# Will this change to a Trainium2 kernel pass its check?

The kernel runs 3 model parts in a row (retnet, t5enc, opt) on the 8 cores of one Trainium2 chip. It is written with Tile and Bass and kept as a source tree under src/, which a build step joins into one file. The check builds it, runs it in the instruction-level simulator with the race detector on, and compares the outputs with a reference. The source before the change passes.

## The change

~~~diff
--- a/src/opt/steps.py
+++ b/src/opt/steps.py
@@ -7,7 +7,6 @@
 from src.opt.outproj import out_proj
 from src.opt.qkv import qkv
 from src.opt.sums import combine
-SEMAPHORES = READERS + 39 + 6
 def store(s, c, n, arrived):
     dst = s.output.out[c * P : (c + 1) * P, :].rearrange("t (b q i f) -> t i q b f", b=2, q=CORES // 2, i=2)[:, n]
     src = s.h[c][:].rearrange("p s (q b) i f -> p (s q) b i f", b=2)[:, :, :, n]
@@ -34,14 +33,17 @@
     for c in range(CHUNKS):
         for n, arrived in enumerate(sums[c][0]):
             store(s, c, n, arrived)
+def open_block(s):
+    s.block = s.exchange.open(s.received(), sems=READERS + 45, stream="opt", readers=READERS)
 def run_plan(s):
-    s.net = Net(s.plan, s.exchange.block)
+    s.net = Net(s.plan, s.block)
     make_plan(s)
     s.plan.trace(s.tc)
-    s.exchange.block.settle()
+    s.block.settle()
 STEPS = {
     "tiles": lambda s: s.allocate(), "consts": state.constants, "late_consts": state.late_constants,
     "vectors": loads.load_vectors, **{f"w_{key}": lambda s, key=key: s.w[key, 0].load_now() for key in "qkvo"}, "columns": state.turn_vectors,
+    "open": open_block, "close": lambda s: s.exchange.close(),
     "table": lambda s: s.nc.scalar.preload_act_table_set("natural_log_exp_and_others"),
     "n": norm.normalize, "t": norm.turn_first, "plan": run_plan,
 }
--- a/src/schedule.py
+++ b/src/schedule.py
@@ -1,18 +1,17 @@
 from src.common.steps import run
 from src.opt import steps as opt
-from src.opt.config import READERS
 from src.retnet import steps as retnet
 from src.t5enc import steps as t5enc
-from src.t5enc.down import late_rows
 RETNET_TO_T5ENC = (
     ("retnet", "hold"), ("t5enc", "load_attention"), ("retnet", "D1 D2 D3 D4 E5 close"),
     ("t5enc", "gains x0 x1 x2 r0 k0,0 q0,0 k1,0 q1,0 x3"), ("retnet", "S0 S1 S2 S3"), ("t5enc", "x4 x5"),
     ("retnet", "S4 S5"), ("t5enc", "load_out load_ffn r1 k0,1 open_first"),
 )
 T5ENC_TO_OPT = (
-    ("opt", "tiles consts"), ("program", "open_rows"), ("opt", "vectors w_q w_k table columns0 columns1"),
-    ("t5enc", "D0 D1 D2 hold"), ("opt", "w_v w_o n0"), ("t5enc", "D3"), ("opt", "t0 n1"), ("t5enc", "D4"), ("opt", "t1 n2"),
-    ("t5enc", "D5,0,2 D5,1,2"), ("opt", "t2 late_consts"),
+    ("opt", "tiles vectors"), ("t5enc", t5enc.LAST), ("opt", "w_q w_k table columns0 columns1"),
+    ("t5enc", "D0 D1 D2 hold_rows"), ("opt", "w_v w_o consts n0"), ("t5enc", "close"), ("opt", "open"),
+    ("t5enc", "D3"), ("opt", "t0 n1"), ("t5enc", "D4"), ("opt", "t1 n2"), ("t5enc", "D5,0,2 D5,1,2"),
+    ("opt", "t2 late_consts"),
 )
 ORDER = (
     ("retnet", "begin"), ("retnet", retnet.ATTENTION), ("retnet", retnet.FFN),
@@ -20,17 +19,10 @@
     *RETNET_TO_T5ENC,
     ("t5enc", t5enc.ATTENTION), ("t5enc", t5enc.FFN),
     *T5ENC_TO_OPT,
-    ("opt", "plan"), ("program", "close"),
+    ("opt", "plan close"),
 )
-def open_rows(layers):
-    t5, opt_layers = layers["t5enc"], layers["opt"]
-    outs = [*t5.next.tiles, *late_rows(t5), *opt_layers.received()]
-    opt_layers.exchange.open(outs, sems=opt.SEMAPHORES + 7, stream="rows", readers=READERS)
 def trace(layers):
-    steps = {
-        "retnet": retnet.STEPS, "t5enc": t5enc.STEPS, "opt": opt.STEPS,
-        "program": {"open_rows": open_rows, "close": lambda layers: layers["opt"].exchange.close()},
-    }
+    steps = {"retnet": retnet.STEPS, "t5enc": t5enc.STEPS, "opt": opt.STEPS}
     for name, order in ORDER:
-        run(layers.get(name, layers), order, steps[name])
+        run(layers[name], order, steps[name])
 
--- a/src/t5enc/down.py
+++ b/src/t5enc/down.py
@@ -29,10 +29,10 @@
             nc.vector.tensor_copy(landing[:, 0, :], own[:]).then_inc(copied, 1)
     if landing is None:
         k.own_rows = own
-        k.next.give(k.exchange.block, tt)
+        k.next.give(k.rows_block, tt)
         k.output.store(tt, k.next.landing(tt))
     else:
-        k.exchange.block.to_rank0(landing, own[:])
+        k.rows_block.to_rank0(landing, own[:])
         k.output.store(tt, landing[:], 2 * q0, 2 * q1)
 def late_rows(k):
     block = [P, CORES, OWN]
--- a/src/t5enc/ffn.py
+++ b/src/t5enc/ffn.py
@@ -24,5 +24,5 @@
     nc.vector.tensor_tensor(out=us[:], in0=k.gu[half, j, "u"].ps[:], in1=R, op=ALU.mult)
     hid = k.tile("hid", [P, HALF])
     nc.vector.tensor_tensor(out=hid[:], in0=us[:], in1=ge[:], op=ALU.mult)
-    k.exchange.block.gather((k.hidall[half][j][:], hid[:]))
+    k.hidden_rows = k.hidden_block.gather((k.hidall[half][j][:], hid[:]))
 
--- a/src/t5enc/steps.py
+++ b/src/t5enc/steps.py
@@ -4,7 +4,7 @@
 from src.common.steps import Fillers
 from src.t5enc import attention, ffn, loads, outproj, qkv, start
 from src.t5enc.config import FT, HALF, PAIRS, T, TT
-from src.t5enc.down import down
+from src.t5enc.down import down, late_rows
 from src.t5enc.plan import PLACES, SETS
 ATTENTION = """
 addk1,1 addv0 addv1 addv2 addv3 addv4 addv5 addq0,1
@@ -18,9 +18,9 @@
 open_second gate0,0,1 load_down up0,0,1 gate0,1,1 up0,1,1 spread0,4 hid0,0 hid0,1
 o1,0,0 o1,0,1 X1,0 o1,1,0 o1,1,1 X1,1 gate0,2,0 up0,2,0 ss1,4 close
 open_hidden gate0,2,1 up0,2,1 hid0,2 gate0,3 up0,3 hid0,3 gate0,4 up0,4 hid0,4
-gate1,0 chain1,7 up1,0 spread1,4 hid1,0
-gate1,1 up1,1 hid1,1 gate1,2 up1,2 hid1,2 gate1,3 up1,3 hid1,3 gate1,4 up1,4 hid1,4 close
+gate1,0 chain1,7 up1,0 spread1,4 hid1,0 gate1,1 up1,1 hid1,1 gate1,2 up1,2 hid1,2 gate1,3 up1,3 hid1,3 close
 """
+LAST = "open_rows gate1,4 up1,4 hid1,4 hold_hidden"
 class T5Encoder(Layer):
     def __init__(self, program):
         super().__init__(program, "t5enc", 1, PLACES, SETS)
@@ -45,14 +45,16 @@
     k.hidall = [[k.tile(name, [P, CORES, HALF], slot=j) for name, j in half] for half in places]
     k.x1all.append(k.tile("x1all1", [P, 2, CORES, HALF]))
     k.ssall.append(k.tile("ssall1", [CORES, 2, HALF]))
-    k.exchange.open([*k.hidall[0][:2], k.x1all[1], k.ssall[1]], sems=5)
+    k.hidden_block = k.exchange.open([*k.hidall[0][:2], k.x1all[1], k.ssall[1]], sems=5)
 def open_hidden(k):
-    k.exchange.open(k.hidall[0][2:] + k.hidall[1], sems=8, stream="hid")
+    k.hidden_block = k.exchange.open(k.hidall[0][2:] + k.hidall[1], sems=8, stream="hidden")
+def open_rows(k):
+    k.rows_block = k.exchange.open([*k.next.tiles, *late_rows(k)], sems=7, stream="rows")
 def now(k, chunks):
     for _, emit in chunks:
         emit()
 STEPS = {
-    "open_first": open_first, "open_second": open_second, "open_hidden": open_hidden,
+    "open_first": open_first, "open_second": open_second, "open_hidden": open_hidden, "open_rows": open_rows,
     "close": lambda k: k.exchange.close(),
     "tiles": start.start_tiles, "load_gains": loads.load_gains, "load_attention": loads.load_attention,
     "load_out": loads.load_output_weights, "load_ffn": loads.load_ffn, "last_up": loads.load_last_up, "load_down": loads.load_down,
@@ -68,6 +70,6 @@
     "mix": attention.mix, "o": outproj.project_mix, "X": outproj.finish_x1, "ss": outproj.square_sums,
     "chain": outproj.rstd_chain, "spread": outproj.rstd_spread,
     "gate": ffn.gate, "up": ffn.up, "hid": ffn.hidden, "D": down,
-    "hold": lambda k: k.stream.hold(k.next.arrival),
+    "hold_hidden": lambda k: k.stream.hold(k.hidden_rows), "hold_rows": lambda k: k.stream.hold(k.next.arrival),
 }
 
~~~

## Review

The diff splits the shared rows and opt block in two and keeps the hidden block by name; each is opened through exchange.open and shut through exchange.close. This look asks where those methods are defined, and which lines of src open, close, settle or hold a block or stream.

~~~text
$ grep -rnE 'def (open|close|settle|hold|gather|give|to_rank0|received|arrival)\b|exchange\.|\.hold\(|settle\(|SEMAPHORES|READERS' src
src/retnet/start.py:105:    block = L.exchange.open([L.xall], sems=1)
src/retnet/steps.py:32:    L.exchange.close()
src/retnet/steps.py:36:    L.mix_block = L.exchange.open([*L.mr, *L.x1r.values()], sems=NB + len(EARLY), stream="mix")
src/retnet/steps.py:41:    L.ffn_block = L.exchange.open([*later, *L.hr], sems=len(later) + NB + 1, stream="ffn")
src/retnet/steps.py:43:    L.rows_block = L.exchange.open(L.next.tiles, sems=NB + 1, stream="rows")
src/retnet/steps.py:44:def close(L):
src/retnet/steps.py:45:    L.exchange.close()
src/retnet/steps.py:59:    "hold": lambda L: L.stream.hold(L.hidden_rows),
src/schedule.py:3:from src.opt.config import READERS
src/schedule.py:28:    opt_layers.exchange.open(outs, sems=opt.SEMAPHORES + 7, stream="rows", readers=READERS)
src/schedule.py:32:        "program": {"open_rows": open_rows, "close": lambda layers: layers["opt"].exchange.close()},
src/common/handover.py:6:    def give(self, block, b, c0=0, c1=OWN):
src/common/stream.py:34:    def hold(self, *instructions):
src/common/exchange.py:29:    def settle(self):
src/common/exchange.py:35:    def gather(self, *pairs, sem=None, pattern=TO_ALL, tracked=False):
src/common/exchange.py:74:    def to_rank0(self, buf, src):
src/common/exchange.py:85:    def open(self, outs, sems, stream=None, readers=0):
src/common/exchange.py:94:    def close(self):
src/common/pe.py:16:    def open(self):
src/opt/config.py:11:READERS = 5
src/opt/state.py:46:    def received(self):
src/opt/steps.py:4:from src.opt.config import CHUNKS, LAYERS, READERS, WINDOWS
src/opt/steps.py:10:SEMAPHORES = READERS + 39 + 6
src/opt/steps.py:38:    s.net = Net(s.plan, s.exchange.block)
src/opt/steps.py:41:    s.exchange.block.settle()
src/opt/net.py:21:    def gather(self, name, pairs, deps, times):
src/t5enc/down.py:32:        k.next.give(k.exchange.block, tt)
src/t5enc/down.py:35:        k.exchange.block.to_rank0(landing, own[:])
src/t5enc/steps.py:41:    k.exchange.open([*k.mixall, k.x1all[0], k.ssall[0]], sems=7)
src/t5enc/steps.py:48:    k.exchange.open([*k.hidall[0][:2], k.x1all[1], k.ssall[1]], sems=5)
src/t5enc/steps.py:50:    k.exchange.open(k.hidall[0][2:] + k.hidall[1], sems=8, stream="hid")
src/t5enc/steps.py:56:    "close": lambda k: k.exchange.close(),
src/t5enc/steps.py:71:    "hold": lambda k: k.stream.hold(k.next.arrival),
src/t5enc/outproj.py:23:    k.exchange.block.gather((k.x1all[half][:, m, :, :], own))
src/t5enc/outproj.py:33:    k.exchange.block.gather((every, own[:].rearrange("p c t -> p (c t)")), pattern=ROWS_TO_ALL)
src/t5enc/attention.py:75:    k.exchange.block.gather((k.mixall[half][:, pair], own))
src/t5enc/ffn.py:27:    k.exchange.block.gather((k.hidall[half][j][:], hid[:]))
~~~

The grep pointed to src/common/exchange.py for open (line 85), close (94), settle (29), gather (35) and to_rank0 (74). This look asks how a block takes its semaphores, what a stream name and readers do, which block close ends, and what self.block then is.

~~~text
$ cat -n src/common/exchange.py | sed -n '1,80p'
1	from concourse import bass
2	from src.common.hw import CORES, ENG, GROUPS
3	from src.common.routes import ANY, SHARE, SWAP, address, engines_to
4	RING = 64
5	TO_ALL = "R p f -> S p R f"
6	ROWS_TO_ALL = "R p f -> S (R p) f"
7	def rows(ap):
8	    names = " ".join("abcdef"[: len(ap.shape) - 1])
9	    return ap if len(ap.shape) == 2 else ap.rearrange(f"p {names} -> p ({names})")
10	def slots(ap):
11	    names = " ".join("abcdef"[: len(ap.shape) - 2])
12	    return ap if len(ap.shape) == 3 else ap.rearrange(f"p r {names} -> p r ({names})")
13	class Block:
14	    def __init__(self, tc, cc, sems, readers):
15	        self.tc, self.cc = tc, cc
16	        self.readers, self.free = sems[:readers], sems[readers:]
17	        self.reading, self.sends = {}, 0
18	    def take(self):
19	        return self.free.pop(0)
20	    def _reader(self, count):
21	        if not self.readers:
22	            return None
23	        sem = self.readers[self.sends % len(self.readers)]
24	        self.sends += 1
25	        if sem in self.reading:
26	            self.cc.wait_inc(sem, self.reading[sem], block_collective=True)
27	        self.reading[sem] = count
28	        return sem
29	    def settle(self):
30	        for sem, count in self.reading.items():
31	            self.cc.wait_inc(sem, count, block_collective=True)
32	        self.reading = {}
33	    def wait_entry(self, tiles):
34	        self.cc.wait_entry_barrier(synchronizes=[t[:] for t in tiles])
35	    def gather(self, *pairs, sem=None, pattern=TO_ALL, tracked=False):
36	        sem = self.take() if sem is None else sem
37	        count = 0
38	        for dst, src in pairs:
39	            read = None if tracked else self._reader(self.tc.nc.gpsimd.remote_dma_broadcast_local_sem_inc)
40	            count += self.cc.remote_dma_broadcast_einops(dst, src, remote_sem=sem, local_sem=read, repeat=pattern)
41	        return self.cc.wait_inc(sem, count, acquire=[dst for dst, _ in pairs])
42	    def arrive(self, sem, masks, tiles):
43	        return self.cc.wait_inc(sem, sum(mask.bit_count() for mask in masks), acquire=tiles)
44	    def send(self, transfers, read=None):
45	        if read is None:
46	            read = self._reader(sum(mask.bit_count() for *_, mask in transfers(0)))
47	        for arm in self.tc.SwitchCoreId([ENG.Pool], n=128):
48	            self._send_from(arm, transfers(arm.logical % CORES), read)
49	    def _send_from(self, arm, transfers, read):
50	        fused = []
51	        for x, src, dst, sem, mask in transfers:
52	            to = address(arm, x)
53	            there = bass.Dst(dst, rid=to.rid, pnc=to.pnc, write_sem=sem.sem)
54	            fused.append(bass.RemoteDMATransfer(srcs=[bass.Src(src)], dsts=[there], dma_engine_mask=mask))
55	        if fused:
56	            self.cc.remote_dma_fused(fused, local_sem=read)
57	    def has_read(self, sem, masks, sources):
58	        self.cc.wait_inc(sem, sum(mask.bit_count() for mask in masks), acquire_for_writing=sources)
59	    def pair(self, dst, src, sem):
60	        self.send(lambda rank: [(1, src, dst, sem, ANY)])
61	        return self.arrive(sem, [ANY], [dst])
62	    def share(self, buf, src, sem):
63	        self.send(lambda rank: [(x, src, buf[:, 0, rank // 2], sem, mask) for x, mask in SHARE.items()])
64	        return self.arrive(sem, SHARE.values(), [buf[:, 0]])
65	    def forward(self, buf, sem):
66	        halves = [buf[:, side].rearrange("p q f -> p (q f)") for side in range(2)]
67	        self.send(lambda rank: [(1, halves[0], halves[1], sem, ANY)])
68	        return self.arrive(sem, [ANY], [buf[:, 1]])
69	    def scatter(self, buf, src, part, sem, read):
70	        pairs = lambda rank, x: (src[:, (rank ^ x) // 2, part], buf[:, x // 2 - 1, part])
71	        self.send(lambda rank: [(x, *pairs(rank, x), sem, mask) for x, mask in SWAP.items()], read=read)
72	        self.has_read(read, SWAP.values(), [src[:, :, part]])
73	        return self.arrive(sem, SWAP.values(), [buf[:, :, part]])
74	    def to_rank0(self, buf, src):
75	        sem = self.take()
76	        for arm in self.tc.SwitchCoreId([ENG.Pool], n=128):
77	            if rank := arm.logical % CORES:
78	                self._send_from(arm, [(rank, src, buf[:, rank], sem, engines_to(rank))], None)
79	            else:
80	                others = range(1, CORES)
~~~

Block.take pops from free, which holds sems after readers; with no readers, _reader gives None and gather passes local_sem None. The end of to_rank0, open and close was beyond that range. This look asks what open and close do in order, and what a stream adds.

~~~text
$ cat -n src/common/exchange.py | sed -n '80,112p'
80	                others = range(1, CORES)
81	                self.arrive(sem, [engines_to(x) for x in others], [buf[:, x] for x in others])
82	class Exchange:
83	    def __init__(self, tc):
84	        self.tc, self.guard, self.block, self.begun = tc, None, None, False
85	    def open(self, outs, sems, stream=None, readers=0):
86	        assert self.guard is None, "close the block before"
87	        asked = sems if self.begun else RING
88	        self.begun = True
89	        self.guard = self.tc.collective(
90	            replica_groups=GROUPS, shared_outs=[t[:] for t in outs], sems=asked, stream=stream)
91	        cc = self.guard.__enter__()
92	        self.block = Block(self.tc, cc, list(cc.sems[asked - sems :]), readers)
93	        return self.block
94	    def close(self):
95	        self.guard.__exit__(None, None, None)
96	        self.guard = None
~~~

Apart from exchange.py, the first grep pointed to src/common/stream.py line 34 for hold, which the diff now calls with k.hidden_rows and k.next.arrival. This look asks which instructions hold delays, and until when the held ones are applied.

~~~text
$ cat -n src/common/stream.py | sed -n '1,75p'
1	from contextlib import contextmanager
2	from typing import NamedTuple
3	from src.common.order import after_all
4	LANES = {"bulk": 12, "paced": 3}
5	LANDED = 16
6	class Load(NamedTuple):
7	    name: str
8	    tile: object
9	    out: object
10	    src: object
11	    queue: str = "sync"
12	class Batch:
13	    def __init__(self, stream, lane, done):
14	        self.stream, self.lane, self.done = stream, lane, done
15	        self.counts, self.landed = {}, {}
16	    def issue(self, load):
17	        queue = getattr(self.stream.nc, load.queue)
18	        sem = self.stream.next_semaphore(self.lane)
19	        count = self.counts.get(sem, 0)
20	        if count:
21	            queue.wait_ge(sem, count)
22	        queue.dma_start(out=load.out, in_=load.src).then_inc(sem, LANDED)
23	        self.counts[sem] = count + LANDED
24	        self.landed[load.name] = sem, self.counts[sem]
25	        self.done.setdefault(self.landed[load.name], []).extend([] if load.tile is None else [load.tile])
26	    def wait(self, engine, name):
27	        engine.wait_ge(*self.landed[name])
28	class Stream:
29	    def __init__(self, tc):
30	        self.tc, self.nc = tc, tc.nc
31	        self.rings = {lane: [tc.alloc_semaphore(f"{lane}{i}") for i in range(n)] for lane, n in LANES.items()}
32	        self.turns = dict.fromkeys(LANES, 0)
33	        self.held = []
34	    def hold(self, *instructions):
35	        self.held += instructions
36	    def next_semaphore(self, lane):
37	        ring, turn = self.rings[lane], self.turns[lane]
38	        self.turns[lane] += 1
39	        return ring[turn % len(ring)]
40	    @contextmanager
41	    def section(self, name, done=None, lane="bulk"):
42	        done = {} if done is None else done
43	        with self.tc.tile_critical(name=name, done=done) as marker:
44	            batch = Batch(self, lane, done)
45	            batch.marker = marker
46	            yield batch
47	    def load(self, *loads, lane="bulk", after=()):
48	        with self.section(f"load_{loads[0].name}", lane=lane) as batch:
49	            for one in loads:
50	                batch.issue(one)
51	        after_all(self.tc, batch.marker, [*after, *self.held], "the load is held back for the exchanges beside it")
52	        self.held = []
53	        return batch.marker
~~~

The two reads answered: open asserts that the guard is empty, then enters tc.collective with shared_outs, sems and stream; close exits it. Stream.hold only adds instructions that the next load waits behind. This look asks where tc.collective defines its stream, its semaphores and its exit.

~~~text
$ grep -rnE 'def collective|shared_outs|stream: *(str|Optional)|stream=|entry_barrier|class .*Collective|local_sem' lib/concourse
(library or docs, not printed)
~~~

The grep pointed to lib/concourse/tile_rust.pyi at lines 672, 695 and 828. This look asks how the block's entry barrier, its outs, its stream and its exit are ordered, and how a semaphore ring is reused.

~~~text
$ cat -n lib/concourse/tile_rust.pyi | sed -n '770,849p'
(library or docs, not printed)
~~~

Lines 770 to 849 did not show a collective block's entry or exit; among other things they say that a strict barrier does not wait out sends with local_sem. The same grep also pointed to lines 672 and 695 of that file. This look asks how slots, streams and exits are described there.

~~~text
$ cat -n lib/concourse/tile_rust.pyi | sed -n '640,718p'
(library or docs, not printed)
~~~

Those lines did not show a block's entry; they state that a manual dependency does not wait out sends with local_sem. The diff's outs, sems and stream are still unexplained. This look asks what the docs say of shared_outs, a block's entry, its semaphores and its stream.

~~~text
$ grep -rnE 'shared_outs|wait_entry_barrier|collective\(|stream=|64 sem|wait_inc|acquire_for_writing|block_collective' docs
(library or docs, not printed)
~~~

The docs grep pointed to docs/trainium-docs/programming-models/02-tile.md, lines 328 and 329, for rules on counting waits and the next collective, and line 87 on remote writes. This look asks what those rules require of entry, streams, exits and reused semaphores.

~~~text
$ cat -n docs/trainium-docs/programming-models/02-tile.md | sed -n '318,350p'
(library or docs, not printed)
~~~

Line 329 requires each count wait before the next collective of the same groups and stream, or on the same semaphore. After the change hidden_block and rows_block are used past their close. Line 319 named concourse/tile.py; this look asks how its collective context hands out, reuses and ends semaphores.

~~~text
$ grep -rnE 'class TileCollectiveContext|take_collective_slots|collective_wait_slots|self\._(closed|exited|entered|open|active)|same (semaphore|`*stream)|def (__exit__|wait_inc|wait_entry_barrier|collective)\b|[^_]stream\b.*(key|group|barrier|entry)' lib/concourse/tile.py
(library or docs, not printed)
~~~

The grep pointed to lib/concourse/tile.py: the collective context from line 603, wait_inc at 727, slot retention at 794 to 796, ring places at 1518 and take_collective_slots at 2115. This look asks when wait_inc is legal after another block opened, and what protects a held or reused semaphore.

~~~text
$ cat -n lib/concourse/tile.py | sed -n '727,806p'
(library or docs, not printed)
~~~

Lines 727 to 806 answered in part: a count wait may be traced behind its block's close, within limits set by later collectives. The diff moves opt's tiles and vectors ahead, consts behind columns0 and columns1. Starting from received at src/opt/state.py line 46, this look asks what allocate, constants and turn_vectors touch.

~~~text
$ cat -n src/opt/state.py | sed -n '1,80p'
1	from collections import defaultdict
2	from src.common.consts import fill_above
3	from src.common.handover import HandOver
4	from src.common.hw import CORES, D, F32, KT, OWN, P
5	from src.common.pe import vector_columns
6	from src.common.planner import Plan
7	from src.common.program import Layer
8	from src.opt.config import CHUNKS, EPS, HT, LAYERS, LOAD_SLACK, MASKED, OWN_NORMS, SLOW_LOADS, T, VECTORS
9	from src.opt.loads import Matrix
10	from src.opt.plan import PLACES, ROTATING, SETS
11	from src.opt.ranks import rank_of
12	class Opt(Layer):
13	    def __init__(self, program):
14	        super().__init__(program, "opt", 2, PLACES, SETS)
15	        self.plan = Plan({**ROTATING, "slow": SLOW_LOADS}, rank_of, LOAD_SLACK)
16	        self.rows = []
17	        self.live = {}
18	        self.users = defaultdict(list)
19	        self.vrows = {}
20	    def inlet(self, own):
21	        self.rows = self.tiles("rows", [P, D])
22	        return HandOver(self.rows, lambda c: self.rows[c][:].rearrange("p (r d) -> p r d", r=CORES), own)
23	    def allocate(self):
24	        tile, tiles = self.tile, self.tiles
25	        self.mask, self.eps = tile("mask", [P, T], F32), tile("eps", [P, 1], F32)
26	        rows = [sum(n * LAYERS for g, _, n in VECTORS if g == group) for group in range(2)]
27	        self.vrow = [tile("vrow", [n, P], slot=i) for i, n in enumerate(rows)]
28	        self.vcol = [None, None]
29	        self.bias = tile("bias", [P, 4, OWN])
30	        self.h = tiles("h", [P, 2, CORES // 2, 2, P])
31	        self.m = tiles("m", [P, 3, 2, P])
32	        self.mix = tiles("mix", [P, 2, 2, P])
33	        self.hid = tiles("hid", [P, 2, HT, P])
34	        self.stats = tiles("stats", [P, CORES, 32], F32)
35	        self.h_src = tiles("h_src", [P, 2, P])
36	        self.first_gb, self.first_gb32 = tile("first_gb", [P, 2, KT]), tile("first_gb32", [P, 2, KT], F32)
37	        n = 2 * len(OWN_NORMS)
38	        self.own_gb, self.own_gb32 = tile("own_gb", [P, n, 2]), tile("own_gb32", [P, n, 2], F32)
39	        self.stat, self.stat_t = tiles("stat", [P, 32], F32), tiles("stat_t", [P, 32], F32)
40	        self.q_t = tiles("q_t", [P, 2, P])
41	        self.k_t = [tile(f"k_t{layer}", [P, 2, T]) for layer in range(LAYERS)]
42	        self.v = [tile(f"v{layer}", [P, CHUNKS, OWN]) for layer in range(LAYERS)]
43	        self.res = [tiles(f"res{i}", [P, OWN], F32) for i in range(2)]
44	        self.xn = tiles("xn", [P, OWN])
45	        self.w = {(key, layer): Matrix(self, key, layer) for layer in range(LAYERS) for key in (*"qkvo", "up", "down")}
46	    def received(self):
47	        return [*self.h, *self.m, *self.mix, *self.hid, *self.stats]
48	    def vec(self, name, layer, k):
49	        group, at, rows = self.vrows[name]
50	        at += layer * rows + k
51	        return self.vcol[group][:, at : at + 1]
52	    def h_tile(self, layer, c, k):
53	        if layer == 0:
54	            return self.h[c][:].rearrange("p s q i f -> p (s q i f)")[:, k * P : (k + 1) * P]
55	        return self.h[c][:, k // HT, k % HT // 2, k % 2, :]
56	    def norm_vec(self, kind, layer, which, i):
57	        return self.own_gb32[:, 2 * OWN_NORMS.index((kind, layer)) + which, i : i + 1]
58	def constants(s):
59	    nc = s.nc
60	    for stats in s.stats:
61	        nc.gpsimd.memset(stats[:], 0.0)
62	    nc.gpsimd.memset(s.mask[:], 0.0)
63	    fill_above(nc, s.mask[:, T - P :], MASKED)
64	    nc.vector.memset(s.eps[:], EPS)
65	def late_constants(s):
66	    for stat in s.stat:
67	        s.nc.gpsimd.memset(stat[:], 0.0)
68	def turn_vectors(s, group):
69	    s.vcol[group] = vector_columns(s, "vcol", s.vrow[group], "t")
70	    if group:
71	        s.nc.vector.tensor_copy(s.own_gb32[:], s.own_gb[:])
72	    else:
73	        s.nc.vector.tensor_copy(s.first_gb32[:], s.first_gb[:])
~~~

The last read answered: constants writes stats, a received tile, plus mask and eps, and the new order keeps consts before opt's open and n0; turn_vectors names vrow and gain tiles, while vector_columns' body was not read. Placement of opt tiles beside gate1,4 inputs stays open. Does the check pass with three streams and this placement?

## Verdict

1. The change splits the shared rows and opt block into streams rows and opt, opens rows before gate1,4, and sends hid1,4 and D3 to D5 through closed blocks.
2. Before, hidden counts preceded the rows opening, and one token ordered rows and opt sends. Now tile.py 760-766 lets a count be traced behind its block, within limits set by later collectives; the three streams have different names. Acceptance of sends after close was not read, so it is only likely.
3. Slots: hidden 8, rows 7, opt 50 make 65 against RING 64. If places rotate, which was not read, opt meets only hidden's first slot, whose count is traced before opt opens; rows slots stay apart.
4. Readers: rows passes local_sem None (exchange.py 20-22, 39), so source reuse likely rests on Tile's completion semaphores. Opt keeps five readers, and settle waits for them.
5. Stats is written by constants and received by peers (state.py 46-47, 60-61). Consts is still traced before the opening, whose shared_outs lists stats.
6. hold only delays the next load (stream.py 34, 51-52); hidden_rows is traced before it.
7. A cross-stream block on Pool was not excluded by the lines read; likely harmless.
8. Heaviest open risk: opt tiles, vectors and late_rows now precede gate1,4, up1,4 and hid1,4. PLACES was not read, so a shared byte remains possible; weighed as open but likely safe. The change likely passes.

Forecast: passes.

## The check

~~~text
tile_stack_retnet_t5enc_opt.py: 50 modules, 2269 lines
Relative error of output 0 in the simulator: 4.518e-03
Relative error of output 1 in the simulator: 6.231e-03
Relative error of output 2 in the simulator: 7.882e-03
1 passed
~~~

## What the pass rests on

The check passed, so the open placement risk did not fire. Lines 760 to 766 of lib/concourse/tile.py limit a late count by what has opened since, with exceptions on trn2. Where is _not_settled defined there, and which lines settle a slot or refuse late sends?

~~~text
$ grep -rnE '_not_settled|_settled|_refuse_a_slot_in_two_hands|_token_that_waits_out|next collective|later collective|after its block|superseded|_opened_by_token' lib/concourse/tile.py
(library or docs, not printed)
~~~

The grep pointed to lib/concourse/tile.py: _token_that_waits_out at line 851 and _not_settled at line 901, beside refusals at 2137 to 2191. What do lines 851 to 925 do with a count whose token has been taken by a later collective: raise, or drop the wait?

~~~text
$ cat -n lib/concourse/tile.py | sed -n '848,925p'
(library or docs, not printed)
~~~

Lines 851 to 866 choose a token or return None and do not themselves refuse a late count. The diff's other choice is ffn.py's named hidden_block. The first grep placed give in src/common/handover.py: how many rows slots does one give take?

~~~text
$ cat -n src/common/handover.py | sed -n '1,40p'
1	from src.common.hw import OWN, P
2	class HandOver:
3	    def __init__(self, tiles, landing, own):
4	        self.tiles, self.landing, self.own = tiles, landing, own
5	        self.arrival = None
6	    def give(self, block, b, c0=0, c1=OWN):
7	        self.arrival = block.gather((self.landing(b)[:, :, c0:c1], self.own(b)[:, c0:c1]), tracked=True)
8	class Output:
9	    def __init__(self, nc, ids, out):
10	        self.nc, self.ids, self.out = nc, ids, out
11	    def store(self, block, src, c0=0, c1=OWN, engine="sync"):
12	        rows = self.out[block * P : (block + 1) * P, :].rearrange("t (r d) -> t r d", d=OWN)
13	        self.copy(rows[:, :, c0:c1], src, engine)
14	    def copy(self, dst, src, engine="sync"):
15	        getattr(self.nc, engine).dma_start(out=dst, in_=src, cond=self.ids.rank(engine) == 0)
~~~

HandOver.give takes one slot per call through gather with tracked=True (line 7). The diff lists D0 to D5 in src/schedule.py and seven rows slots in src/t5enc/steps.py. Which D steps call give and which call to_rank0, and so are all seven taken?

~~~text
$ cat -n src/t5enc/down.py | sed -n '1,45p'
1	from src.common.hw import CORES, OWN, P
2	from src.common.pe import Sum
3	from src.t5enc.config import FT, TH
4	def down(k, tt, part=0, parts=1):
5	    nc, tc = k.nc, k.tc
6	    half, i = divmod(tt, TH)
7	    wd = k.wd[:].rearrange("p i (q m) -> p i m q", m=2)
8	    q0, q1 = part * P // parts, (part + 1) * P // parts
9	    tiles = [(j, r) for j in range(FT) for r in range(CORES)]
10	    hidden = lambda n: (k.hidall[half][tiles[n][0]][:, tiles[n][1], i * P : (i + 1) * P], wd[:, tiles[n][1] * FT + tiles[n][0], :, q0:q1])
11	    total = Sum(k, "down", [P, 2, q1 - q0], len(tiles), hidden, "down", ends=False)
12	    own = k.tile("yown", [P, 2 * (q1 - q0)])
13	    landing = k.rows[tt, part] if tt >= TH else None
14	    summed, stored, copied = k.down_sems
15	    acc = total.open()
16	    done = {(summed, 1): [*k.hidall[half], k.wd, k.x1res, k.ident]}
17	    done[stored, 1] = [acc, own]
18	    if landing is not None:
19	        done[copied, 1] = [landing]
20	    with tc.tile_critical(name=f"down_{tt}_{part}", done=done):
21	        total.run()
22	        for m in range(2):
23	            last = nc.tensor.matmul(acc[:, m, :], k.x1res[:, m, tt * P : (tt + 1) * P], k.ident[:, q0:q1], start=False, stop=m == 1)
24	        last.then_inc(summed, 1)
25	        nc.vector.wait_ge(summed, 1)
26	        nc.vector.tensor_copy(own[:].rearrange("t (q m) -> t m q", m=2), acc[:]).then_inc(stored, 1)
27	        if landing is not None:
28	            nc.vector.wait_ge(stored, 1)
29	            nc.vector.tensor_copy(landing[:, 0, :], own[:]).then_inc(copied, 1)
30	    if landing is None:
31	        k.own_rows = own
32	        k.next.give(k.rows_block, tt)
33	        k.output.store(tt, k.next.landing(tt))
34	    else:
35	        k.rows_block.to_rank0(landing, own[:])
36	        k.output.store(tt, landing[:], 2 * q0, 2 * q1)
37	def late_rows(k):
38	    block = [P, CORES, OWN]
39	    half = [P, CORES, OWN // 2]
40	    k.rows = {(TH, 0): k.tile("late_rows", block), (TH + 1, 0): k.tile("more_rows", block)}
41	    k.rows |= {(TH + 2, part): tile for part, tile in enumerate(k.tiles("last_rows", half))}
42	    k.down_sems = [k.tc.alloc_semaphore(f"down_{name}") for name in ("summed", "stored", "copied")]
43	    return list(k.rows.values())
~~~

The result answered: down.py calls give below TH and to_rank0 from TH on (lines 30 to 35), one slot each; the change lists D0 to D5 with D5 in two parts, so seven takes match sems=7. Does hid1,4 need the closed hidden_block, or would the block open at that moment serve?

hid1,4 is traced after open_rows, when exchange.block is already the rows block. The named hidden_block keeps the eighth hidden slot and the block that listed the hidall tiles in shared_outs. With exchange.block, hid1,4 takes the first of seven rows slots for a tile that the rows block never listed. D0 to D4 and D5's first part take the other six, and take() in D5's second part pops an empty list. The build should fail there with IndexError, unless Tile likely refuses the unlisted hidall destination earlier.

~~~diff
--- a/src/t5enc/ffn.py
+++ b/src/t5enc/ffn.py
@@ -24,5 +24,5 @@
     nc.vector.tensor_tensor(out=us[:], in0=k.gu[half, j, "u"].ps[:], in1=R, op=ALU.mult)
     hid = k.tile("hid", [P, HALF])
     nc.vector.tensor_tensor(out=hid[:], in0=us[:], in1=ge[:], op=ALU.mult)
-    k.hidden_rows = k.hidden_block.gather((k.hidall[half][j][:], hid[:]))
+    k.hidden_rows = k.exchange.block.gather((k.hidall[half][j][:], hid[:]))
 
~~~

Refused while the kernel is built, before any core runs: most likely IndexError, pop from empty list, in Block.take from to_rank0 in D5's second part; a Tile refusal of the unlisted hidall destination is second.

~~~text
tile_stack_retnet_t5enc_opt.py: 50 modules, 2269 lines
src/main.py:20: in tile_stack_retnet_t5enc_opt_kernel
src/schedule.py:27: in schedule__trace
src/common/steps.py:8: in common_steps__run
src/t5enc/ffn.py:27: in t5enc_ffn__hidden
src/common/exchange.py:40: in gather
E   AssertionError: tc.collective: hidall1_last_537_3504 is not a declared shared_outs AP
1 failed
~~~

## Why

In the changed kernel, src/t5enc/steps.py opens rows before hid1,4, so exchange.block is then the rows block, whose outs are next.tiles and late_rows. src/t5enc/ffn.py sends hid1,4 through hidden_block, whose opening listed hidall[0][2:] and hidall[1]; that version passed. With exchange.block in that line, the build stopped at ffn.py:27 because hidall1_last was not a declared shared_outs AP. The runs do not isolate the stream names, slot counts, readers or the earlier placement of opt's tiles.

The try was rightly forecast as refused, but its forecast slipped in ranking IndexError first: the unlisted destination was refused at exchange.py:40, inside gather, before a later take could empty the list.

In these runs, hidall gathers held through a block whose opening listed their destination, and one failed through a block that did not list it.

Read before the verdict: src/common/exchange.py:1-80, src/common/exchange.py:80-112, src/common/stream.py:1-75, lib/concourse/tile_rust.pyi:770-849, lib/concourse/tile_rust.pyi:640-718, docs/trainium-docs/programming-models/02-tile.md:318-350, lib/concourse/tile.py:727-806, src/opt/state.py:1-80.
